# Will this change to a Trainium2 kernel pass its check?

The kernel runs 3 model parts in a row (vith, stable3, phimoe) on the 8 cores of one Trainium2 chip. It is written with Tile and Bass and kept as a source tree under src/, which a build step joins into one file. The check builds it, runs it in the instruction-level simulator with the race detector on, and compares the outputs with a reference. The source before the change passes.

## The change

~~~diff
--- a/src/phimoe/load.py
+++ b/src/phimoe/load.py
@@ -6,11 +6,11 @@
     return [Load(w, *((w[:, :, n * c.FF:(n + 1) * c.FF], rows_of(env.ins["phimoe_" + name][e, :, :])) for n, name in enumerate(("w_gate", "w_up"))))]
 def down(env):
     env.w_down3, loads = {}, []
-    rows = [env.ins["phimoe_w_down"][e, :, :].rearrange("(j m) d -> m j d", m=c.FT) for e in range(c.EXPERTS)]
+    rows = [env.ins["phimoe_w_down"][e, :, :].rearrange("(j m) d -> j m d", m=c.FT) for e in range(c.EXPERTS)]
     for n in range(4):
         for e in range(c.EXPERTS):
             w = env.w_down3[e, n] = env.place("phimoe.w_down", 4 * e + n)
-            loads.append(Load(w, *((w[64 * (m % 2):64 * (m % 2) + 64, m // 2, :], rows[e][m, :, n * 512:(n + 1) * 512]) for m in range(c.FT))))
+            loads.append(Load(w, *((w[64 * odd:64 * odd + 64, 0:4 - odd, :], rows[e][:, odd::2, n * 512:(n + 1) * 512]) for odd in range(2))))
     return loads
 def gates(env):
     g = env.gates = env.place("phimoe.gates")
--- a/src/schedule.py
+++ b/src/schedule.py
@@ -19,7 +19,7 @@
     env.arena = Arena(sbuf, psum, bufs, SBUF_BYTES)
     print("arena peak", env.arena.peak)
     env.stream, env.rank0, env.moves = Stream(env), Rank0(env), {}
-    env.x1, env.x1_parts, env.h2T_all, env.hidT, env.got, env.y0, env.got_mix, env.got3, env.w_in = {}, {}, {}, {}, {}, {}, {}, {}, {}
+    env.x1, env.x1_parts, env.h2T_all, env.hidT, env.got, env.y0, env.got_mix, env.got3, env.w_in, env.mixT = ({} for _ in range(10))
     with tc.manual_schedule(engines={PE, ACT, DVE, POOL}):
         begin(env)
         vith(env)
@@ -50,14 +50,13 @@
         ln2.clear(env, g)
     bias = fold.Bias(env, (attend.MIX, 0, 1)).steps()
     attn.run(env, bias[0:5])
-    for g in c.GROUPS:
-        oproj.begin(env, g)
+    oproj.begin(env, c.Z)
     for n in range(3):
         oproj.piece(env, c.Z, n)
+    oproj.begin(env, c.R)
     h2 = ln2.normalize(env, c.Z)
     oproj.piece(env, c.R, 0)
     ln2.turned(env, c.Z, h2)
-    down.open_exchanges(env, c.Z)
     ln2.keep(env, c.Z)
     oproj.piece(env, c.R, 1)
     oproj.piece(env, c.R, 2)
@@ -65,13 +64,15 @@
     for step in bias[5:]:
         step()
     warm.pe(env, 10, 2)
-    up.run(env, c.Z, [lambda: ln2.turned(env, c.R, h2), lambda: ln2.keep(env, c.R)], fold.weight_steps(env),
+    weights = fold.weight_steps(env)
+    up.run(env, c.Z, [lambda: ln2.turned(env, c.R, h2), lambda: ln2.keep(env, c.R)], weights[0:6],
            lambda last: env.stream.start(moe_load.up(env, 0), after=last))
+    down.open_exchanges(env, c.Z)
     lm_hand.open_exchanges(env)
     down.open_exchanges(env, c.R)
     layer.begin(env)
     sums = reduce.Reduce(env, c.Z, (0, 1, 2))
-    down.run(env, c.Z, [lambda m=m: sums.begin(m) for m in range(3)])
+    down.run(env, c.Z, [lambda m=m: sums.begin(m) for m in range(3)], weights[6:])
     up.run(env, c.R)
     moe.prepare(env)
     for m in range(3):
--- a/src/stable3/fold.py
+++ b/src/stable3/fold.py
@@ -3,7 +3,6 @@
 from src.common.env import F32
 from src.stable3 import config as c
 OP = mybir.AluOpType
-ACT = mybir.ActivationFunctionType
 STRIP = 32
 def columns(env):
     b = env.b_cols = env.place("stable3.b_cols")
@@ -30,6 +29,6 @@
     return [lambda k=k: _weight(env, k) for k in range(c.KT)]
 def _weight(env, k):
     lo, hi, gain = env.w_lo[:, :, k, :], env.w_hi[:, :, k, :], env.consts.column
-    env.nc.scalar.activation(lo, lo, ACT.Copy, scale=gain("stable3_g_a", k))
+    env.nc.vector.tensor_scalar_mul(lo, lo, gain("stable3_g_a", k))
     env.nc.vector.scalar_tensor_tensor(lo, hi, gain("stable3_g_a", c.KT + k), lo, op0=OP.mult, op1=OP.add)
 
--- a/src/vith/attn.py
+++ b/src/vith/attn.py
@@ -1,5 +1,5 @@
 from concourse import mybir
-from src.common import attend, mm, turn
+from src.common import attend, mm
 from src.common.env import BF16
 from src.common.exchange import Exchange
 from src.vith import config as c
@@ -37,29 +37,18 @@
         attend.weights(env, env.pT[self.g][:, first:first + n, j, :], ps[:], c.SCALE)
 class Mix:
     def __init__(self, env, g):
-        self.env, self.g, self.rows = env, g, {}
-        self.sendA, self.sendB = env.place(g.buf("mixA")), env.place(g.buf("mixB"))
+        self.env, self.g, self.rows = env, g, env.place(g.buf("mix"))
     def values(self, n):
         env, pT = self.env, self.env.pT[self.g]
-        ps = env.bank((attend.MIX, attend.SCORES[0])[n % 2], [128, c.HEADS, c.HD + 1], name="mix")
+        ps = env.bank((attend.MIX, *attend.SCORES[0:1], attend.SCORES[1])[n % 3], [128, c.HEADS, c.HD + 1], name="mix")
         for h in range(c.HEADS):
             mm.group(env, ps[:, h, :], [(pT[:, h, j, n * 128:(n + 1) * 128], env.v[:, j, h, :]) for j in range(c.TILES)])
-        rows = self.rows[n] = env.place("vith.mix", n % 3)
-        attend.divide(env, rows[:].rearrange("p (h e) -> p h e", h=c.HEADS), ps[:], c.HEADS, c.HD)
-    def turn(self, n):
-        env, rows = self.env, self.rows[n]
-        pA, pB = (env.bank(attend.SCORES[1] + x, [128, 128], BF16, "mixT") for x in range(2))
-        turn.block(env, pA[:], rows[:, 0:128])
-        turn.block(env, pB[0:32, :], rows[:, 128:160])
-        own = slice(16 * n, 16 * n + 16)
-        mm.copy(env, "act", self.sendA[:, :, own], pA[:].rearrange("p (s b) -> p s b", b=16))
-        mm.copy(env, "dve", self.sendB[:, :, own], pB[0:32, :].rearrange("p (s b) -> p s b", b=16))
+        attend.divide(env, self.rows[:, n, :].rearrange("p (h e) -> p h e", h=c.HEADS), ps[:], c.HEADS, c.HD)
     def send(self):
-        self.env.moves[self.g, "mix"].send(("rearrange", self.sendA, "R p S j -> S p R j", {}),
-                                           ("rearrange", self.sendB, "R (x b) S j -> S (R b) x j", {"b": 16}))
+        self.env.moves[self.g, "mix"].scatter(self.rows, "R (S b) i f -> S (i b) R f", b=16)
 def open_exchange(env, g):
-    env.got_mix[g] = env.place(g.buf("gotA")), env.place(g.buf("gotB"))
-    env.moves[g, "mix"] = Exchange(env, *env.got_mix[g])
+    env.got_mix[g] = env.place(g.buf("got_mix"))
+    env.moves[g, "mix"] = Exchange(env, env.got_mix[g])
 def run(env, fillers):
     env.pT = {}
     z0, z1, r = Unit(env, c.Z, (0,)), Unit(env, c.Z, (1,)), Unit(env, c.R, (0, 1))
@@ -76,19 +65,16 @@
     z.values(0)
     r.rows()
     z.values(1)
-    for n in range(4):
+    back[0]()
+    z.values(2)
+    back[1]()
+    z.values(3)
+    z.send()
+    for n in range(2, 6):
         back[n]()
-        z.turn(n)
-        if n < 2:
-            z.values(n + 2)
-    z.send()
-    back[4]()
-    back[5]()
     mm.load_table(env, ACT.Gelu_apprx_tanh)
     m = Mix(env, c.R)
     m.values(0)
     m.values(1)
-    m.turn(0)
-    m.turn(1)
     m.send()
 
--- a/src/vith/down.py
+++ b/src/vith/down.py
@@ -6,13 +6,16 @@
     env.got[g] = [env.place(g.buf("got"), m) for m in range(3)]
     for m, (_, width) in enumerate(c.cuts()):
         env.moves[g, "down", m] = Exchange(env, env.got[g][m][:, :, 0:width])
-def run(env, g, between=()):
+def run(env, g, between=(), fillers=()):
+    fillers = list(fillers)
     for m, (at, width) in enumerate(c.cuts()):
         part = env.place(g.buf("part"), m)
         for n in range(g.tiles):
             ps = env.bank(BANKS[(g.tiles * m + n) % 3], [128, width], name="down")
             mm.group(env, ps[:], [(env.hidT[g][:, f, n * 128:(n + 1) * 128], env.w_down[:, f, at:at + width]) for f in range(c.FT)])
             mm.copy(env, "act" if n % 2 else "dve", part[:, n, 0:width], ps[:])
+            if fillers:
+                fillers.pop(0)()
         env.moves[g, "down", m].scatter(part[:, :, 0:width], "R (S b) i d -> S (R b) i d", b=16)
         if m < len(between):
             between[m]()
--- a/src/vith/load.py
+++ b/src/vith/load.py
@@ -10,13 +10,11 @@
     loads.insert(3, Load(b, *((b[:, n * 160:(n + 1) * 160], env.ins["vith_b_" + x][:].unsqueeze(0)) for n, x in enumerate("qkv"))))
     return loads
 def rest(env):
-    w_o = env.ins["vith_w_o"][:, :].rearrange("(r f) d -> r f d", r=8)
-    A, B = env.w_oA, env.w_oB = env.place("vith.w_oA"), env.place("vith.w_oB")
+    w_o = env.w_o = env.place("vith.w_o")
     env.b_o, env.b_down = env.place("vith.b_o"), env.place("vith.b_down")
     env.w_up, env.w_down = env.place("vith.w_up"), env.place("vith.w_down")
     return [
-        Load(A, (A[:], w_o[:, 0:128, :].rearrange("r p d -> p r d"))),
-        Load(B, *((B[16 * r:16 * r + 16, :, :], w_o[r, 128:160, :].rearrange("(x b) d -> b x d", b=16)) for r in range(8))),
+        Load(w_o, (w_o[:], rows_of(env.ins["vith_w_o"]))),
         Load(env.b_o, (env.b_o[:], env.ins["vith_b_o"][:].unsqueeze(0))),
         Load(env.b_down, (env.b_down[:], env.ins["vith_b_down"][:].partition_broadcast(64))),
         Load(env.w_up, (env.w_up[:], rows_of(env.ins["vith_w_up"]))),
--- a/src/vith/oproj.py
+++ b/src/vith/oproj.py
@@ -1,13 +1,21 @@
+from src.common import mm, turn
+from src.common.env import BF16
 from src.vith import config as c
 def begin(env, g):
+    mixT, got = env.place(g.buf("mixT")), env.got_mix[g][:].rearrange("t r f -> t (r f)")
+    for half in range(2):
+        n = c.KT // 2
+        ps = env.bank(6 + half, [128, n, g.own], BF16, "mixT")
+        for k in range(n):
+            turn.block(env, ps[:, k, :], turn.features(got, c.KT, half * n + k))
+        mm.copy(env, "act" if half else "dve", mixT[:, half * n:half * n + n, :], ps[:])
+    env.mixT[g] = mixT
     env.x1[g] = [env.bank((0 if g is c.Z else 3) + n, [g.own, width], name="x1") for n, (_, width) in enumerate(c.cuts())]
 def piece(env, g, n):
-    nc, (gotA, gotB), (at, width) = env.nc, env.got_mix[g], c.cuts()[n]
+    nc, (at, width) = env.nc, c.cuts()[n]
     out, cols = env.x1[g][n][:], slice(at, at + width)
     nc.tensor.matmul(out, env.consts.ones[0:1, 0:g.own], env.b_o[:, cols], start=True, stop=False)
     nc.tensor.matmul(out, env.consts.ident[0:g.own, 0:g.own], env.x_own[g][:, cols], start=False, stop=False)
-    for r in range(8):
-        nc.tensor.matmul(out, gotA[:, r, :], env.w_oA[:, r, cols], start=False, stop=False)
-    for x in range(2):
-        nc.tensor.matmul(out, gotB[:, x, :], env.w_oB[:, x, cols], start=False, stop=x == 1)
+    for k in range(c.KT):
+        nc.tensor.matmul(out, env.mixT[g][:, k, :], env.w_o[:, k, cols], start=False, stop=k == c.KT - 1)
 
--- a/src/vith/plan.py
+++ b/src/vith/plan.py
@@ -10,9 +10,7 @@
     Buf("vith.qk", (P, 320), BF16, "vith.qkv", "vith.qkv", 3),
     Buf("vith.v", (P, c.TILES, c.HEADS, c.HD + 1), BF16, "vith.qkv", "vith.attn.r"),
     Buf("vith.qkT", (P, 4, c.TOKENS), BF16, "start", "vith.attn.r"),
-    Buf("vith.mix", (P, 160), BF16, "vith.attn.z", "vith.attn.r", 3),
-    Buf("vith.w_oA", (P, 8, c.DIM), BF16, "start", "vith.oproj.r"),
-    Buf("vith.w_oB", (P, 2, c.DIM), BF16, "start", "vith.oproj.r"),
+    Buf("vith.w_o", (P, c.KT, c.DIM), BF16, "start", "vith.oproj.r"),
     Buf("vith.b_o", (1, c.DIM), BF16, "start", "vith.oproj.r"),
     Buf("vith.b_down", (64, c.DIM), BF16, "start", "vith.up.z"),
     Buf("vith.w_up", (P, c.KT, c.FF), BF16, "start", "vith.up.r"),
@@ -25,10 +23,9 @@
     turned = at("ln2") if g is c.Z else "vith.up.z"
     return (
         Buf(g.buf("pT"), (P, c.HEADS, c.TILES, g.tokens), BF16, "vith.attn.z", at("attn")),
-        Buf(g.buf("mixA"), (P, 8, g.own), BF16, at("attn"), at("oproj")),
-        Buf(g.buf("mixB"), (32, 8, g.own), BF16, at("attn"), at("oproj")),
-        Buf(g.buf("gotA"), (P, 8, g.own), BF16, "start", at("oproj")),
-        Buf(g.buf("gotB"), (P, 2, g.own), BF16, "start", at("oproj")),
+        Buf(g.buf("mix"), (P, g.tiles, 160), BF16, at("attn"), at("oproj")),
+        Buf(g.buf("got_mix"), (g.own, 8, 160), BF16, "start", at("oproj")),
+        Buf(g.buf("mixT"), (P, c.KT, g.own), BF16, at("oproj"), at("oproj")),
         Buf(g.buf("x_own"), (g.own, c.DIM), BF16, "start", at("oproj")),
         Buf(g.buf("x1_hi"), (P, c.DIM), BF16, "vith.attn.z", at("reduce")),
         Buf(g.buf("x1_lo"), (P, c.DIM), BF16, "vith.attn.z", at("reduce")),
~~~

## Review

The change rewrites the mix exchange of vith, moves down.open_exchanges, shifts fold weights to the vector engine and merges w_down loads. What order of steps and engine setup does schedule.py give before the change?

~~~text
$ cat -n src/schedule.py | sed -n '1,80p'
1	import concourse.bass as bass
2	from concourse import mybir
3	from src.common import attend, consts, warm
4	from src.common.arena import Arena
5	from src.common.consts import Consts
6	from src.common.rank0 import Rank0
7	from src.common.stream import Stream
8	from src.phimoe import config as mc, hand as moe_hand, layer as moe, load as moe_load, plan as moe_plan, route
9	from src.stable3 import fold, hand as lm_hand, layer, load as lm_load, oproj as lm_oproj, plan as lm_plan, reduce as lm_reduce
10	from src.vith import attn, config as c, down, front, ln2, load, oproj, plan, reduce, up
11	PE, ACT, DVE, POOL = (getattr(mybir.EngineType, name) for name in ("PE", "Activation", "DVE", "Pool"))
12	SBUF_BYTES = 205 * 1024
13	def run(env, stack):
14	    tc, nc = env.tc, env.nc
15	    bufs = consts.BUFFERS + warm.BUFFERS + plan.BUFFERS + lm_plan.BUFFERS + moe_plan.BUFFERS
16	    sbuf = stack.enter_context(tc.tile_pool(name="arena", bufs=1))
17	    psum = stack.enter_context(tc.tile_pool(name="banks", bufs=1, space=bass.MemoryType.PSUM))
18	    env.small = stack.enter_context(tc.tile_pool(name="small", bufs=4))
19	    env.arena = Arena(sbuf, psum, bufs, SBUF_BYTES)
20	    print("arena peak", env.arena.peak)
21	    env.stream, env.rank0, env.moves = Stream(env), Rank0(env), {}
22	    env.x1, env.x1_parts, env.h2T_all, env.hidT, env.got, env.y0, env.got_mix, env.got3, env.w_in = {}, {}, {}, {}, {}, {}, {}, {}, {}
23	    with tc.manual_schedule(engines={PE, ACT, DVE, POOL}):
24	        begin(env)
25	        vith(env)
26	        stable3(env)
27	        phimoe(env)
28	def begin(env):
29	    env.consts = k = Consts(env)
30	    warm.begin(env)
31	    env.stream.start([k.columns_load(0)] + load.first(env) + [k.columns_load(1)] + lm_load.qkv(env) + load.rest(env) + lm_load.rest(env)
32	                     + moe_load.gates(env))
33	    load.own_rows(env)
34	    env.qkT = env.place("vith.qkT")
35	    attend.pad(env, env.qkT, 2)
36	    k.make_columns(0)
37	    warm.pe(env, 22, 7)
38	    front.begin(env)
39	def constants(env):
40	    env.consts.rest()
41	    env.consts.make_columns(1)
42	    fold.columns(env)
43	    for g in c.GROUPS:
44	        attn.open_exchange(env, g)
45	    route.constants(env)
46	def vith(env):
47	    front.run(env, constants)
48	    for g in c.GROUPS:
49	        ln2.open_exchanges(env, g)
50	        ln2.clear(env, g)
51	    bias = fold.Bias(env, (attend.MIX, 0, 1)).steps()
52	    attn.run(env, bias[0:5])
53	    for g in c.GROUPS:
54	        oproj.begin(env, g)
55	    for n in range(3):
56	        oproj.piece(env, c.Z, n)
57	    h2 = ln2.normalize(env, c.Z)
58	    oproj.piece(env, c.R, 0)
59	    ln2.turned(env, c.Z, h2)
60	    down.open_exchanges(env, c.Z)
61	    ln2.keep(env, c.Z)
62	    oproj.piece(env, c.R, 1)
63	    oproj.piece(env, c.R, 2)
64	    h2 = ln2.normalize(env, c.R)
65	    for step in bias[5:]:
66	        step()
67	    warm.pe(env, 10, 2)
68	    up.run(env, c.Z, [lambda: ln2.turned(env, c.R, h2), lambda: ln2.keep(env, c.R)], fold.weight_steps(env),
69	           lambda last: env.stream.start(moe_load.up(env, 0), after=last))
70	    lm_hand.open_exchanges(env)
71	    down.open_exchanges(env, c.R)
72	    layer.begin(env)
73	    sums = reduce.Reduce(env, c.Z, (0, 1, 2))
74	    down.run(env, c.Z, [lambda m=m: sums.begin(m) for m in range(3)])
75	    up.run(env, c.R)
76	    moe.prepare(env)
77	    for m in range(3):
78	        sums.finish(m)
79	    warm.pe(env, 8, 3)
80	    lm_hand.run(env, env.y0[c.Z][0:c.Z.own, :], (6, 7))
~~~

Schedule lines 1-80 show the calls of begin, vith, stable3 and phimoe and the steps of vith up to line 80; the body of stable3 is not in them. How does src/common/arena.py place buffers by first and last step, and which dependencies does it put between successive owners of the same bytes?

~~~text
$ cat -n src/common/arena.py | sed -n '1,63p'
1	import random
2	from dataclasses import dataclass
3	from concourse import mybir
4	from src.common import clock
5	BANK = 2048
6	GRAIN = 64
7	@dataclass(frozen=True)
8	class Buf:
9	    name: str
10	    shape: tuple
11	    dtype: object
12	    first: str
13	    last: str
14	    copies: int = 1
15	    @property
16	    def bytes(self):
17	        n = mybir.dt.size(self.dtype)
18	        for d in self.shape[1:]:
19	            n *= d
20	        return -(-n // GRAIN) * GRAIN
21	    @property
22	    def life(self):
23	        return clock.at(self.first), clock.at(self.last)
24	def _fit(bufs):
25	    placed, offsets = [], {}
26	    for b in bufs:
27	        size, (lo, hi) = b.bytes * b.copies, b.life
28	        assert lo <= hi, f"{b.name}: lives backwards"
29	        at = 0
30	        for o, n in sorted((o, n) for o, n, (s, e) in placed if s <= hi and lo <= e):
31	            if at + size <= o:
32	                break
33	            at = max(at, o + n)
34	        placed.append((at, size, (lo, hi)))
35	        offsets[b.name] = at
36	    return offsets, max(o + n for o, n, _ in placed)
37	def solve(bufs, limit):
38	    rng = random.Random(1)
39	    by_size = sorted(bufs, key=lambda b: (-b.bytes * b.copies, b.name))
40	    best = _fit(by_size)
41	    for _ in range(400):
42	        if best[1] <= limit:
43	            break
44	        best = min(best, _fit(sorted(by_size, key=lambda b: -b.bytes * b.copies * rng.uniform(0.5, 2))), key=lambda f: f[1])
45	    assert best[1] <= limit, f"the buffers need {best[1]} bytes of {limit}"
46	    return best
47	class Arena:
48	    def __init__(self, sbuf, psum, bufs, limit):
49	        self.sbuf, self.psum = sbuf, psum
50	        self.bufs = {b.name: b for b in bufs}
51	        assert len(self.bufs) == len(bufs), "two buffers of one name"
52	        self.offsets, self.peak = solve(bufs, limit)
53	        self.count = 0
54	    def place(self, name, copy=0):
55	        b = self.bufs[name]
56	        assert 0 <= copy < b.copies
57	        self.count += 1
58	        label = f"{name.replace('.', '_')}_{self.count}"
59	        return self.sbuf.tile(list(b.shape), b.dtype, name=label, tag=label, offset=self.offsets[name] + copy * b.bytes)
60	    def bank(self, first, shape, dtype, name="ps"):
61	        self.count += 1
62	        label = f"{name}_{self.count}"
63	        return self.psum.tile(list(shape), dtype, name=label, tag=label, offset=first * BANK)
~~~

arena.py places by closed clock intervals, pinning offsets only. Which lifetimes does src/vith/plan.py give mix, got and others beside w_o?

~~~text
$ cat -n src/vith/plan.py | sed -n '1,43p'
1	from src.common.arena import Buf
2	from src.common.env import BF16, P
3	from src.vith import config as c
4	ONCE = (
5	    Buf("vith.x", (P, c.DIM), BF16, "start", "vith.qkv", 6),
6	    Buf("vith.xn", (P, c.DIM), BF16, "vith.qkv", "vith.qkv", 4),
7	    Buf("vith.hT", (P, c.KT, c.TOKENS), BF16, "vith.qkv", "vith.qkv"),
8	    Buf("vith.w_qkv", (P, 3, c.KT, 160), BF16, "start", "vith.qkv"),
9	    Buf("vith.b_qkv", (1, c.QKV), BF16, "start", "vith.qkv"),
10	    Buf("vith.qk", (P, 320), BF16, "vith.qkv", "vith.qkv", 3),
11	    Buf("vith.v", (P, c.TILES, c.HEADS, c.HD + 1), BF16, "vith.qkv", "vith.attn.r"),
12	    Buf("vith.qkT", (P, 4, c.TOKENS), BF16, "start", "vith.attn.r"),
13	    Buf("vith.mix", (P, 160), BF16, "vith.attn.z", "vith.attn.r", 3),
14	    Buf("vith.w_oA", (P, 8, c.DIM), BF16, "start", "vith.oproj.r"),
15	    Buf("vith.w_oB", (P, 2, c.DIM), BF16, "start", "vith.oproj.r"),
16	    Buf("vith.b_o", (1, c.DIM), BF16, "start", "vith.oproj.r"),
17	    Buf("vith.b_down", (64, c.DIM), BF16, "start", "vith.up.z"),
18	    Buf("vith.w_up", (P, c.KT, c.FF), BF16, "start", "vith.up.r"),
19	    Buf("vith.w_down", (P, c.FT, c.DIM), BF16, "start", "vith.down.r"),
20	)
21	def _group(g):
22	    def at(stage):
23	        return "stable3.qkv" if (stage, g) == ("reduce", c.R) else f"vith.{stage}.{g.name}"
24	    last = "stable3.reduce" if g is c.Z else "phimoe.hand"
25	    turned = at("ln2") if g is c.Z else "vith.up.z"
26	    return (
27	        Buf(g.buf("pT"), (P, c.HEADS, c.TILES, g.tokens), BF16, "vith.attn.z", at("attn")),
28	        Buf(g.buf("mixA"), (P, 8, g.own), BF16, at("attn"), at("oproj")),
29	        Buf(g.buf("mixB"), (32, 8, g.own), BF16, at("attn"), at("oproj")),
30	        Buf(g.buf("gotA"), (P, 8, g.own), BF16, "start", at("oproj")),
31	        Buf(g.buf("gotB"), (P, 2, g.own), BF16, "start", at("oproj")),
32	        Buf(g.buf("x_own"), (g.own, c.DIM), BF16, "start", at("oproj")),
33	        Buf(g.buf("x1_hi"), (P, c.DIM), BF16, "vith.attn.z", at("reduce")),
34	        Buf(g.buf("x1_lo"), (P, c.DIM), BF16, "vith.attn.z", at("reduce")),
35	        Buf(g.buf("h2"), (g.own, c.DIM), BF16, at("ln2"), turned),
36	        Buf(g.buf("h2T"), (P, c.KT // 2, g.own), BF16, at("ln2"), turned, 2),
37	        Buf(g.buf("h2T_all"), (P, 8, c.KT // 2, g.own), BF16, "vith.attn.z", at("up"), 2),
38	        Buf(g.buf("hidT"), (P, c.FT, g.tokens), BF16, at("up"), at("down")),
39	        Buf(g.buf("part"), (P, g.tiles, 512), BF16, at("down"), at("reduce"), 3),
40	        Buf(g.buf("got"), (P, g.tiles, 512), BF16, "vith.ln2.z", at("reduce"), 3),
41	        Buf(g.buf("y0"), (P, c.DIM), BF16, "vith.ln2.r", last),
42	    )
43	BUFFERS = ONCE + _group(c.Z) + _group(c.R)
~~~

mixT.r is only vith.oproj.r, h2.z and h2T.z only vith.ln2.z. In which order does src/common/clock.py list the steps that lifetimes refer to, so that overlap of two buffers can be decided?

~~~text
$ cat -n src/common/clock.py | sed -n '1,11p'
1	STAGES = (
2	    "start",
3	    "vith.qkv", "vith.attn.z", "vith.attn.r",
4	    "vith.oproj.z", "vith.ln2.z", "vith.oproj.r", "vith.ln2.r",
5	    "vith.up.z", "vith.down.z", "vith.up.r", "vith.reduce.z", "stable3.hand", "vith.down.r",
6	    "stable3.qkv", "stable3.first", "stable3.attn", "phimoe.hand",
7	    "phimoe.up", "stable3.reduce", "phimoe.down", "phimoe.reduce",
8	    "end",
9	)
10	def at(stage):
11	    return STAGES.index(stage)
~~~

The clock puts vith.oproj.z, vith.ln2.z, vith.oproj.r in turn, so the bytes of mixT.r and of h2.z or h2T.z may coincide. What do turn.block and turn.features, which the new oproj.begin calls, do?

~~~text
$ grep -rnE . src/common/turn.py
1:def block(env, out, x):
2:    rows = x.shape[0]
3:    env.nc.tensor.transpose(out, x, env.consts.ident[:rows, :rows])
4:def features(x, tiles, k):
5:    return x.rearrange("t (p k) -> t k p", k=tiles)[:, k, :]
~~~

How do src/vith/ln2.py turned and normalize use h2, which the moved oproj.begin may now collide with?

~~~text
$ cat -n src/vith/ln2.py | sed -n '1,44p'
1	from src.common import mm, norm, turn
2	from src.common.env import BF16
3	from src.common.exchange import Exchange
4	from src.vith import config as c
5	def normalize(env, g):
6	    mean, rstd = norm.stats_of(env, [[x[:] for x in env.x1[g]]], c.EPS)
7	    h2 = env.place(g.buf("h2"))
8	    shift = norm.shift_of(env, mean, rstd)
9	    for n, (at, width) in enumerate(c.cuts()):
10	        out, x = h2[:, at:at + width], env.x1[g][n][:]
11	        if n == 0:
12	            norm.apply(env, "act", out, x, rstd, shift)
13	        else:
14	            norm.normalize(env, out, x, mean, rstd)
15	    return h2
16	def open_exchanges(env, g):
17	    env.h2T_all[g] = [env.place(g.buf("h2T_all"), x) for x in range(2)]
18	    for x in range(2):
19	        env.moves[g, "h2T", x] = Exchange(env, env.h2T_all[g][x])
20	def turned(env, g, h2):
21	    n = c.KT // 2
22	    for x in range(2):
23	        h2T = env.place(g.buf("h2T"), x)
24	        ps = [env.bank(bank, [128, n, g.own], BF16, "h2T") for bank in (6 if g is c.Z else 2, 7)]
25	        for k in range(n):
26	            turn.block(env, ps[k % 2][:, k, :], turn.features(h2, c.KT, n * x + k))
27	        for k in range(n):
28	            norm.gain_bias(env, "act" if k % 2 else "dve", h2T[:, k, :], ps[k % 2][:, k, :],
29	                           env.consts.column("vith_g_m", n * x + k), env.consts.column("vith_b_m", n * x + k))
30	        env.moves[g, "h2T", x].gather(h2T, "R p k j -> S p R k j")
31	def keep(env, g):
32	    hi, lo = env.x1_parts[g]
33	    for n, (at, width) in enumerate(c.cuts()):
34	        cols = (slice(0, g.own), slice(at, at + width))
35	        mm.copy(env, "act", hi[cols], env.x1[g][n][:])
36	        env.nc.vector.tensor_sub(lo[cols], env.x1[g][n][:], hi[cols])
37	    own = slice(0, g.own)
38	    env.nc.vector.tensor_add(lo[own, :], lo[own, :], env.b_down[own, :])
39	def clear(env, g):
40	    env.x1_parts[g] = env.place(g.buf("x1_hi")), env.place(g.buf("x1_lo"))
41	    for part in env.x1_parts[g]:
42	        for row in (32, 64):
43	            if row >= g.own:
44	                env.nc.gpsimd.memset(part[row:row * 2, :], 0.0)
~~~

The hazards are mixT.r, placed in schedule order before h2.z but declared for a later stage, the scatter shape, the w_down3 slices and the late weights. Which buffers does src/stable3 declare?

~~~text
$ grep -rnE 'Buf\(|^(P|CORES|TOKENS|FF|FT|KT|DIM|WIDTH|HEADS|HD|EXPERTS|OWN|QKV|[A-Z0-9_]+)(, [A-Z0-9_]+)* = ' src/stable3
src/stable3/config.py:1:TOKENS, DIM, HALF = 512, 2560, 1280
src/stable3/config.py:2:TILES, KT = 4, HALF // 128
src/stable3/config.py:3:HEADS, HD, ROPE = 4, 80, 10
src/stable3/config.py:4:WIDTH = HEADS * HD
src/stable3/config.py:5:EPS, SCALE = 1e-6, 0.111803399
src/stable3/config.py:6:OWN = 64
src/stable3/config.py:7:MIX = ((0, 128), (128, 128), (256, 64))
src/stable3/config.py:8:PT = (0, 512, 896, 1152, 1280)
src/stable3/hand.py:6:N = c.KT // 2
src/stable3/layer.py:5:ACT = mybir.ActivationFunctionType
src/stable3/layer.py:6:OUT = (4, 5, 6, 7)
src/stable3/attn.py:4:PAIR = 2
src/stable3/plan.py:4:BUFFERS = (
src/stable3/plan.py:5:    Buf("stable3.w_lo", (P, 3, c.KT, c.WIDTH), BF16, "start", "stable3.first"),
src/stable3/plan.py:6:    Buf("stable3.w_hi", (P, 3, c.KT, c.WIDTH), BF16, "start", "vith.down.z"),
src/stable3/plan.py:7:    Buf("stable3.b_cols", (P, 2 * c.KT, 32), BF16, "start", "vith.up.z"),
src/stable3/plan.py:8:    Buf("stable3.bias", (P, 3 * c.WIDTH), BF16, "start", "stable3.first"),
src/stable3/plan.py:9:    Buf("stable3.w_o", (P, 3, c.DIM), BF16, "start", "phimoe.hand"),
src/stable3/plan.py:10:    Buf("stable3.trig", (P, 2, c.TILES, c.ROPE), BF16, "start", "stable3.first"),
src/stable3/plan.py:11:    Buf("stable3.zn", (c.OWN, c.HALF), BF16, "stable3.hand", "stable3.hand"),
src/stable3/plan.py:12:    Buf("stable3.zT", (P, c.KT // 2, c.OWN), BF16, "stable3.hand", "stable3.hand", 2),
src/stable3/plan.py:13:    Buf("stable3.zT_all", (P, 8, c.KT // 2, c.OWN), BF16, "vith.up.z", "stable3.qkv", 2),
src/stable3/plan.py:14:    Buf("stable3.hT", (P, c.KT, P), BF16, "stable3.hand", "stable3.first", c.TILES),
src/stable3/plan.py:15:    Buf("stable3.qk", (P, 2 * c.HEADS, c.HD), BF16, "stable3.qkv", "stable3.first", 4),
src/stable3/plan.py:16:    Buf("stable3.turned", (P, 4, 2 * c.HEADS, c.ROPE), BF16, "stable3.qkv", "stable3.first", 2),
src/stable3/plan.py:17:    Buf("stable3.v", (P, c.TILES, c.HEADS, c.HD + 1), BF16, "vith.down.z", "stable3.attn"),
src/stable3/plan.py:18:    Buf("stable3.qkT", (P, 2 * c.HEADS, c.TOKENS), BF16, "vith.down.z", "stable3.attn"),
src/stable3/plan.py:19:    Buf("stable3.pT", (P, c.HEADS, c.PT[-1]), BF16, "stable3.first", "stable3.attn"),
src/stable3/plan.py:20:    Buf("stable3.mix", (P, c.WIDTH), BF16, "stable3.first", "stable3.attn", 2),
src/stable3/plan.py:21:    Buf("stable3.mixT", (P, 3, c.TOKENS), BF16, "vith.down.z", "phimoe.hand"),
src/stable3/plan.py:22:    Buf("stable3.part.0", (P, 2, c.DIM // 2), BF16, "stable3.first", "phimoe.hand", 2),
src/stable3/plan.py:23:    Buf("stable3.got.0", (P, 2, c.DIM // 2), BF16, "vith.up.r", "phimoe.hand", 2),
src/stable3/plan.py:24:    Buf("stable3.part.1", (P, 2, c.DIM // 2), BF16, "stable3.attn", "stable3.reduce", 2),
src/stable3/plan.py:25:    Buf("stable3.got.1", (P, 2, c.DIM // 2), BF16, "stable3.first", "stable3.reduce", 2),
src/stable3/plan.py:26:    Buf("stable3.y1.0", (P, c.DIM), BF16, "stable3.first", "phimoe.reduce"),
src/stable3/plan.py:27:    Buf("stable3.y1.1", (P, c.DIM), BF16, "stable3.reduce", "phimoe.reduce"),
src/stable3/fold.py:5:OP = mybir.AluOpType
src/stable3/fold.py:6:ACT = mybir.ActivationFunctionType
src/stable3/fold.py:7:STRIP = 32
src/stable3/oproj.py:4:CUTS = ((0, 512), (512, 512), (1024, 256))
~~~

w_hi lives until vith.down.z. Which buffers, sizes and constants does src/phimoe declare, on which the arena offsets of mixT.r, h2.z and h2T.z and the shape of w_down depend?

~~~text
$ grep -rnE 'Buf\(|^[A-Z0-9_]+(, [A-Z0-9_]+)* = ' src/phimoe
src/phimoe/config.py:1:TOKENS, DIM, KT = 256, 2048, 16
src/phimoe/config.py:2:EXPERTS, FF = 2, 448
src/phimoe/config.py:3:CHUNK, CHUNKS = 64, TOKENS // 64
src/phimoe/config.py:4:EPS = 1e-6
src/phimoe/config.py:5:OWN = 32
src/phimoe/config.py:6:FT = 7
src/phimoe/config.py:7:HALVES = 2
src/phimoe/config.py:8:HALF = DIM // HALVES
src/phimoe/expert.py:4:ACT = mybir.ActivationFunctionType
src/phimoe/route.py:5:OP = mybir.AluOpType
src/phimoe/route.py:6:AX = mybir.AxisListType
src/phimoe/route.py:7:GATE, MASK, POS, SLOT, TOTAL = range(5)
src/phimoe/plan.py:5:SLOTS = c.EXPERTS * c.CHUNK
src/phimoe/plan.py:6:BUFFERS = (
src/phimoe/plan.py:7:    Buf("phimoe.w_in.0", (P, c.KT, 2 * c.FF), BF16, "vith.up.z", "phimoe.up"),
src/phimoe/plan.py:8:    Buf("phimoe.w_in.1", (P, c.KT, 2 * c.FF), BF16, "stable3.first", "phimoe.up"),
src/phimoe/plan.py:9:    Buf("phimoe.w_down", (P, 4, c.DIM // 4), BF16, "phimoe.hand", "phimoe.down", 4 * c.EXPERTS),
src/phimoe/plan.py:10:    Buf("phimoe.gates", (P, 2, c.EXPERTS), BF16, "start", "phimoe.down"),
src/phimoe/plan.py:11:    Buf("phimoe.route", (P, 6, 2, c.EXPERTS), F32, "vith.up.z", "phimoe.down"),
src/phimoe/plan.py:12:    Buf("phimoe.upper", (P, P), BF16, "start", "vith.down.z"),
src/phimoe/plan.py:13:    Buf("phimoe.all_ones", (P, P), BF16, "start", "vith.down.z"),
src/phimoe/plan.py:14:    Buf("phimoe.iota", (P, c.CHUNK), F32, "start", "phimoe.down"),
src/phimoe/plan.py:15:    Buf("phimoe.sel", (P, 2, SLOTS), BF16, "vith.up.z", "phimoe.down", 2),
src/phimoe/plan.py:16:    Buf("phimoe.spread", (P, 2, SLOTS), BF16, "vith.up.z", "phimoe.down"),
src/phimoe/plan.py:17:    Buf("phimoe.back", (SLOTS, 2, P), BF16, "vith.up.z", "phimoe.down", 2),
src/phimoe/plan.py:18:    Buf("phimoe.flag", (1, 1), mybir.dt.int32, "vith.up.z", "phimoe.down"),
src/phimoe/plan.py:19:    Buf("phimoe.hn", (c.OWN, c.DIM), BF16, "phimoe.hand", "phimoe.hand"),
src/phimoe/plan.py:20:    Buf("phimoe.h_all", (P, 2, c.DIM), BF16, "stable3.first", "phimoe.down"),
src/phimoe/plan.py:21:    Buf("phimoe.hT", (P, c.KT, SLOTS), BF16, "phimoe.up", "phimoe.down"),
src/phimoe/plan.py:22:    Buf("phimoe.silu", (P, 4, c.CHUNK), F32, "phimoe.up", "phimoe.down", c.EXPERTS),
src/phimoe/plan.py:23:    Buf("phimoe.hid", (P, 4, c.CHUNK), BF16, "phimoe.up", "phimoe.down", 2 * c.EXPERTS),
src/phimoe/plan.py:24:    Buf("phimoe.y", (SLOTS, c.DIM), BF16, "phimoe.up", "phimoe.down"),
src/phimoe/plan.py:25:    Buf("phimoe.extra", (P, 2, c.DIM), BF16, "phimoe.up", "phimoe.down"),
src/phimoe/plan.py:26:    Buf("phimoe.part", (P, 2, c.HALF), BF16, "phimoe.down", "phimoe.reduce", c.HALVES),
src/phimoe/plan.py:27:    Buf("phimoe.got", (P, 2, c.HALF), BF16, "stable3.first", "phimoe.reduce", c.HALVES),
src/phimoe/plan.py:28:    Buf("phimoe.y2", (c.OWN, c.HALF), BF16, "phimoe.reduce", "phimoe.reduce", c.HALVES),
~~~

phimoe FT is 7, so the even and odd slices have 4 and 3 rows and fit. Which pages of docs describe pool.tile with an offset and its waits?

~~~text
$ grep -rnE 'offset=N|offset=[a-z0-9]+\)|pool\.tile\(.*offset|tile placed|placed tile|manual_schedule' docs
(library or docs, not printed)
~~~

The search pointed to docs/trainium-docs/programming-models/02-tile.md lines 29, 48 to 56 and 184 to 194 for tile offsets and fixed engine order. What do the lines from 46 on say of a read of an older tile after a newer one was written over it?

~~~text
$ cat -n docs/trainium-docs/programming-models/02-tile.md | sed -n '46,80p'
(library or docs, not printed)
~~~

02-tile.md line 48 says a first write waits for the last use of earlier-written tiles on its bytes; line 62 says the compile stops at a single instruction that has one tile to read and a second one to write where both share bytes. Does rows_of in src/vith/load.py put weight row p times ten plus k at partition p, column k, as turn.features does?

~~~text
$ cat -n src/vith/load.py | sed -n '1,32p'
1	from src.common.stream import Load
2	from src.vith import config as c
3	def rows_of(w):
4	    return w[:, :].rearrange("(p k) n -> p k n", p=128)
5	def first(env):
6	    env.x = [env.place("vith.x", i) for i in range(c.TILES)]
7	    loads = [Load(x, (x[:], env.ins["vith_x"][i * 128:(i + 1) * 128, :])) for i, x in enumerate(env.x)]
8	    w, b = env.w_qkv, env.b_qkv = env.place("vith.w_qkv"), env.place("vith.b_qkv")
9	    loads.insert(2, Load(w, *((w[:, n, :, :], rows_of(env.ins["vith_w_" + x])) for n, x in enumerate("qkv"))))
10	    loads.insert(3, Load(b, *((b[:, n * 160:(n + 1) * 160], env.ins["vith_b_" + x][:].unsqueeze(0)) for n, x in enumerate("qkv"))))
11	    return loads
12	def rest(env):
13	    w_o = env.ins["vith_w_o"][:, :].rearrange("(r f) d -> r f d", r=8)
14	    A, B = env.w_oA, env.w_oB = env.place("vith.w_oA"), env.place("vith.w_oB")
15	    env.b_o, env.b_down = env.place("vith.b_o"), env.place("vith.b_down")
16	    env.w_up, env.w_down = env.place("vith.w_up"), env.place("vith.w_down")
17	    return [
18	        Load(A, (A[:], w_o[:, 0:128, :].rearrange("r p d -> p r d"))),
19	        Load(B, *((B[16 * r:16 * r + 16, :, :], w_o[r, 128:160, :].rearrange("(x b) d -> b x d", b=16)) for r in range(8))),
20	        Load(env.b_o, (env.b_o[:], env.ins["vith_b_o"][:].unsqueeze(0))),
21	        Load(env.b_down, (env.b_down[:], env.ins["vith_b_down"][:].partition_broadcast(64))),
22	        Load(env.w_up, (env.w_up[:], rows_of(env.ins["vith_w_up"]))),
23	        Load(env.w_down, (env.w_down[:], rows_of(env.ins["vith_w_down"]))),
24	    ]
25	def own_rows(env):
26	    core = env.nc.sync.partition_id()
27	    rows = env.ins["vith_x"][:, :].rearrange("(i s b) d -> i s b d", s=8, b=16)
28	    env.x_own = {}
29	    for g in c.GROUPS:
30	        env.x_own[g] = env.place(g.buf("x_own"))
31	        for n in range(g.tiles):
32	            env.nc.sync.dma_start(out=env.x_own[g][16 * n:16 * n + 16, :], in_=rows[g.first + n, core, :, :])
~~~

rows_of at load.py line 4 matches turn.features. What weighs most is the early writing of mixT.r before h2 of Z under the fixed engine order. Does the check stop there?

## Verdict

1. The change adds mixT.r, declared vith.oproj.r only (plan.py); h2.z and h2T.z are declared vith.ln2.z only. arena.py line 30 lets disjoint stages share bytes.
2. In stage order ln2.z precedes oproj.r. In schedule.py oproj.begin(R) now writes mixT.r before ln2.normalize(Z) writes h2.z; its last readers are oproj.piece(R, 1) and piece(R, 2), after ln2.turned(Z). Before, the pieces of R read the mix from gotA and gotB, alive from start.
3. Apart from mixT.r, h2.z and h2T.z, the printed plans show the same buffers live at both stages. First fit therefore likely puts them in the same lowest gap. The arena's final order was not computed; the overlap is open but likely.
4. 02-tile.md line 48: a tile's first write waits for the last use of tiles written earlier on its bytes. If h2.z shares mixT.r's bytes, its first writes wait for piece(R, 2) on PE; PE's fixed order (schedule.py line 23) has turned(Z) first, whose transposes need h2. That is a cycle.
5. Closed: phimoe FT is 7, so slices of 4 and 3 rows fit; rows_of matches turn.features; w_hi lives through vith.down.z, covering weights[6:].
6. Open: the partition limits of the scatter "S (i b) R f" and the arena peak. They weigh less.
7. Likely result: deadlock.

Forecast: deadlock.

## The check

~~~text
tile_stack_vith_stable3_phimoe.py: 44 modules, 1483 lines
E   concourse.bass_interp.DeadlockException: Deadlock detected!
E   Tile phimoe_w_down_354_2970 (needed by I-5121, InstRemoteWaitInc from src/common/stream.py:12) is waiting for a slot of tag 'phimoe_w_down_354' (without tag= or offset=, a tile's tag is its name) of pool 'arena' (bufs=1); live tiles on the bytes of that tag's free slots: stable3_w_lo_16_127.
E   Tile phimoe_w_down_348_2964 (needed by I-5115, InstRemoteWaitInc from src/common/stream.py:12) is waiting for a slot of tag 'phimoe_w_down_348' (without tag= or offset=, a tile's tag is its name) of pool 'arena' (bufs=1); live tiles on the bytes of that tag's free slots: stable3_w_lo_16_127.
E   Tile phimoe_w_down_352_2968 (needed by I-5119, InstRemoteWaitInc from src/common/stream.py:12) is waiting for a slot of tag 'phimoe_w_down_352' (without tag= or offset=, a tile's tag is its name) of pool 'arena' (bufs=1); live tiles on the bytes of that tag's free slots: stable3_w_lo_16_127.
E   Tile phimoe_w_down_350_2966 (needed by I-5117, InstRemoteWaitInc from src/common/stream.py:12) is waiting for a slot of tag 'phimoe_w_down_350' (without tag= or offset=, a tile's tag is its name) of pool 'arena' (bufs=1); live tiles on the bytes of that tag's free slots: stable3_w_lo_16_127.
E   Tile vith_h2_z_144_981 (needed by I-986, InstTensorScalarPtr from src/common/norm.py:26) is waiting for a slot of tag 'vith_h2_z_144' (without tag= or offset=, a tile's tag is its name) of pool 'arena' (bufs=1); live tiles on the bytes of that tag's free slots: vith_mixT_r_138_954.
E   If tiles on the same bytes must be live at the same time, give one of them other bytes, for example with offset= or a larger ring window.
Core 0 deadlocked waiting for tile slot phimoe_w_down_354_2970 (space=SB, bytes=524288, tag=Some("phimoe_w_down_354_arena_95")) in I-5121
Core 0 deadlocked waiting for tile slot phimoe_w_down_348_2964 (space=SB, bytes=524288, tag=Some("phimoe_w_down_348_arena_95")) in I-5115
Core 0 deadlocked waiting for tile slot phimoe_w_down_352_2968 (space=SB, bytes=524288, tag=Some("phimoe_w_down_352_arena_95")) in I-5119
Core 0 deadlocked waiting for tile slot phimoe_w_down_350_2966 (space=SB, bytes=524288, tag=Some("phimoe_w_down_350_arena_95")) in I-5117
Core 0 deadlocked waiting for tile slot vith_h2_z_144_981 (space=SB, bytes=327680, tag=Some("vith_h2_z_144_arena_95")) in I-986
Core 0 deadlocked waiting for tile slot vith_h2_z_144_981 (space=SB, bytes=327680, tag=Some("vith_h2_z_144_arena_95")) in I-985
(cores stuck: [0]; every core's waits and its program are in check.log)
1 failed
~~~

## Finding the cause

The message names vith_h2_z_144 waiting on vith_mixT_r_138, as the review expected, and phimoe_w_down waiting on stable3_w_lo. Which other waits on mixT_r, h2_z, h2T_z or w_lo does check.log print?

~~~text
$ grep -rnE 'arena peak|mixT_r|h2_z|stable3_w_lo|h2T_z' check.log
16290:Core 0 deadlocked waiting for tile slot vith_h2_z_144_981 (space=SB, bytes=327680, tag=Some("vith_h2_z_144_arena_95")) in instruction I-986
16291:Core 0 deadlocked waiting for tile slot vith_h2_z_144_981 (space=SB, bytes=327680, tag=Some("vith_h2_z_144_arena_95")) in instruction I-985
18348:I-160:  SP DMACopy out=[sym_ap(stable3_w_lo_16_127)] in=[sym_ap(stable3_w_q)] queue=qSPDynamicHW mode=Copy oob_is_err=True cce_op=AluOpType.bypass single_packet=False ant_dge_precooked=True  update:S[load_1_10]+=16 layer=timed_kernel
18349:I-161:  SP DMACopy out=[sym_ap(stable3_w_lo_16_127)] in=[sym_ap(stable3_w_k)] queue=qSPDynamicHW mode=Copy oob_is_err=True cce_op=AluOpType.bypass single_packet=False ant_dge_precooked=True  update:S[load_1_10]+=16 layer=timed_kernel
18350:I-162:  SP DMACopy out=[sym_ap(stable3_w_lo_16_127)] in=[sym_ap(stable3_w_v)] queue=qSPDynamicHW mode=Copy oob_is_err=True cce_op=AluOpType.bypass single_packet=False ant_dge_precooked=True  update:S[load_1_10]+=16 layer=timed_kernel
21901:E   Tile phimoe_w_down_354_2970 (needed by I-5121, InstRemoteWaitInc from src/common/stream.py:12) is waiting for a slot of tag 'phimoe_w_down_354' (without tag= or offset=, a tile's tag is its name) of pool 'arena' (bufs=1); live tiles on the bytes of that tag's free slots: stable3_w_lo_16_127.
21902:E   Tile phimoe_w_down_348_2964 (needed by I-5115, InstRemoteWaitInc from src/common/stream.py:12) is waiting for a slot of tag 'phimoe_w_down_348' (without tag= or offset=, a tile's tag is its name) of pool 'arena' (bufs=1); live tiles on the bytes of that tag's free slots: stable3_w_lo_16_127.
21903:E   Tile phimoe_w_down_352_2968 (needed by I-5119, InstRemoteWaitInc from src/common/stream.py:12) is waiting for a slot of tag 'phimoe_w_down_352' (without tag= or offset=, a tile's tag is its name) of pool 'arena' (bufs=1); live tiles on the bytes of that tag's free slots: stable3_w_lo_16_127.
21904:E   Tile phimoe_w_down_350_2966 (needed by I-5117, InstRemoteWaitInc from src/common/stream.py:12) is waiting for a slot of tag 'phimoe_w_down_350' (without tag= or offset=, a tile's tag is its name) of pool 'arena' (bufs=1); live tiles on the bytes of that tag's free slots: stable3_w_lo_16_127.
21905:E   Tile vith_h2_z_144_981 (needed by I-986, InstTensorScalarPtr from src/common/norm.py:26) is waiting for a slot of tag 'vith_h2_z_144' (without tag= or offset=, a tile's tag is its name) of pool 'arena' (bufs=1); live tiles on the bytes of that tag's free slots: vith_mixT_r_138_954.
~~~

The listing shows I-985 and I-986 waiting on h2_z and no wait on h2T_z. Where does the changed src/schedule.py, from attn.run on, place oproj.begin of R, and at which line is the w_down load of phimoe started?

~~~text
$ cat -n src/schedule.py | sed -n '46,115p'
46	def vith(env):
47	    front.run(env, constants)
48	    for g in c.GROUPS:
49	        ln2.open_exchanges(env, g)
50	        ln2.clear(env, g)
51	    bias = fold.Bias(env, (attend.MIX, 0, 1)).steps()
52	    attn.run(env, bias[0:5])
53	    oproj.begin(env, c.Z)
54	    for n in range(3):
55	        oproj.piece(env, c.Z, n)
56	    oproj.begin(env, c.R)
57	    h2 = ln2.normalize(env, c.Z)
58	    oproj.piece(env, c.R, 0)
59	    ln2.turned(env, c.Z, h2)
60	    ln2.keep(env, c.Z)
61	    oproj.piece(env, c.R, 1)
62	    oproj.piece(env, c.R, 2)
63	    h2 = ln2.normalize(env, c.R)
64	    for step in bias[5:]:
65	        step()
66	    warm.pe(env, 10, 2)
67	    weights = fold.weight_steps(env)
68	    up.run(env, c.Z, [lambda: ln2.turned(env, c.R, h2), lambda: ln2.keep(env, c.R)], weights[0:6],
69	           lambda last: env.stream.start(moe_load.up(env, 0), after=last))
70	    down.open_exchanges(env, c.Z)
71	    lm_hand.open_exchanges(env)
72	    down.open_exchanges(env, c.R)
73	    layer.begin(env)
74	    sums = reduce.Reduce(env, c.Z, (0, 1, 2))
75	    down.run(env, c.Z, [lambda m=m: sums.begin(m) for m in range(3)], weights[6:])
76	    up.run(env, c.R)
77	    moe.prepare(env)
78	    for m in range(3):
79	        sums.finish(m)
80	    warm.pe(env, 8, 3)
81	    lm_hand.run(env, env.y0[c.Z][0:c.Z.own, :], (6, 7))
82	    down.run(env, c.R)
83	    warm.pe(env, 8, 6)
84	def stable3(env):
85	    moe.load_flag(env)
86	    for half in range(2):
87	        lm_oproj.open_exchanges(env, half)
88	    moe_hand.open_exchange(env)
89	    moe.open_exchanges(env)
90	    lm_reduce.begin(env)
91	    env.rank0.publish(env.outs[0], env.y0[c.Z][0:c.Z.own, :], 2, 4)
92	    last = layer.first_half(env, reduce.Reduce(env, c.R, (6, 7, 6)).all)
93	    env.stream.start(moe_load.up(env, 1), after=last)
94	    env.rank0.store()
95	    layer.second_half(env)
96	    warm.pe(env, 10, 2)
97	    lm_reduce.run(env, env.y0[c.Z], 0, (0, 1, 2, 3))
98	    parts = [layer.second_oproj(env, 0)]
99	    moe_hand.run(env)
100	    parts.append(layer.second_oproj(env, 1))
101	    for side, part in enumerate(parts):
102	        lm_oproj.send(env, 1, side, part)
103	    env.rank0.publish(env.outs[0], env.y0[c.R][0:c.R.own, :], 0, 2)
104	    env.rank0.publish(env.outs[1], env.y1[0][0:32, :], 0, 2)
105	    env.rank0.store()
106	def phimoe(env):
107	    warm.pe(env, 20, 0)
108	    moe.first(env, lambda last: env.stream.start(moe_load.down(env), after=last))
109	    moe.run(env)
110	    lm_reduce.run(env, env.y0[c.Z], 1, (4, 5, 6, 7))
111	    env.rank0.publish(env.outs[1], env.y1[1][0:32, :], 2, 2)
112	    env.rank0.store()
113	    for half in range(mc.HALVES):
114	        env.rank0.publish(env.outs[2], moe.reduce(env, half), 0, 2, half * mc.HALF)
115	    env.rank0.store()
~~~

The changed schedule begins R's oproj on line 56, before normalize of Z on line 57, and starts the w_down load on line 108. How do the lines of _group in the changed src/vith/plan.py state the lifetime of mixT?

~~~text
$ cat -n src/vith/plan.py | sed -n '18,41p'
18	)
19	def _group(g):
20	    def at(stage):
21	        return "stable3.qkv" if (stage, g) == ("reduce", c.R) else f"vith.{stage}.{g.name}"
22	    last = "stable3.reduce" if g is c.Z else "phimoe.hand"
23	    turned = at("ln2") if g is c.Z else "vith.up.z"
24	    return (
25	        Buf(g.buf("pT"), (P, c.HEADS, c.TILES, g.tokens), BF16, "vith.attn.z", at("attn")),
26	        Buf(g.buf("mix"), (P, g.tiles, 160), BF16, at("attn"), at("oproj")),
27	        Buf(g.buf("got_mix"), (g.own, 8, 160), BF16, "start", at("oproj")),
28	        Buf(g.buf("mixT"), (P, c.KT, g.own), BF16, at("oproj"), at("oproj")),
29	        Buf(g.buf("x_own"), (g.own, c.DIM), BF16, "start", at("oproj")),
30	        Buf(g.buf("x1_hi"), (P, c.DIM), BF16, "vith.attn.z", at("reduce")),
31	        Buf(g.buf("x1_lo"), (P, c.DIM), BF16, "vith.attn.z", at("reduce")),
32	        Buf(g.buf("h2"), (g.own, c.DIM), BF16, at("ln2"), turned),
33	        Buf(g.buf("h2T"), (P, c.KT // 2, g.own), BF16, at("ln2"), turned, 2),
34	        Buf(g.buf("h2T_all"), (P, 8, c.KT // 2, g.own), BF16, "vith.attn.z", at("up"), 2),
35	        Buf(g.buf("hidT"), (P, c.FT, g.tokens), BF16, at("up"), at("down")),
36	        Buf(g.buf("part"), (P, g.tiles, 512), BF16, at("down"), at("reduce"), 3),
37	        Buf(g.buf("got"), (P, g.tiles, 512), BF16, "vith.ln2.z", at("reduce"), 3),
38	        Buf(g.buf("y0"), (P, c.DIM), BF16, "vith.ln2.r", last),
39	    )
40	BUFFERS = ONCE + _group(c.Z) + _group(c.R)
~~~

The log shows waits I-985 and I-986 on h2_z alone among the h2 names; schedule lines 56 to 62 show R's begin ahead of normalize of Z and its last pieces after. Does an earlier first stage for mixT.r end the cycle?

The build message says vith_h2_z_144 waits for a slot held by live vith_mixT_r_138. plan.py line 28 declares mixT.r for vith.oproj.r only, line 32 declares h2.z for vith.ln2.z only, so arena.py line 30 lets them share bytes. But schedule.py line 56, set by the change, writes mixT.r before line 57 writes h2.z. The first writes of h2.z (I-985 on ACT, I-986 on DVE) wait for the last reads of mixT.r in piece(R, 1) and piece(R, 2), lines 61 and 62; on PE these stand behind the transposes of turned(Z), line 59, which read h2.z. That is a cycle. The phimoe_w_down waits on stable3_w_lo are likely its consequence, since w_lo's later readers cannot run.

~~~diff
--- a/src/vith/plan.py
+++ b/src/vith/plan.py
@@ -25,7 +25,7 @@
         Buf(g.buf("pT"), (P, c.HEADS, c.TILES, g.tokens), BF16, "vith.attn.z", at("attn")),
         Buf(g.buf("mix"), (P, g.tiles, 160), BF16, at("attn"), at("oproj")),
         Buf(g.buf("got_mix"), (g.own, 8, 160), BF16, "start", at("oproj")),
-        Buf(g.buf("mixT"), (P, c.KT, g.own), BF16, at("oproj"), at("oproj")),
+        Buf(g.buf("mixT"), (P, c.KT, g.own), BF16, "vith.oproj.z", at("oproj")),
         Buf(g.buf("x_own"), (g.own, c.DIM), BF16, "start", at("oproj")),
         Buf(g.buf("x1_hi"), (P, c.DIM), BF16, "vith.attn.z", at("reduce")),
         Buf(g.buf("x1_lo"), (P, c.DIM), BF16, "vith.attn.z", at("reduce")),
~~~

With mixT.r declared from vith.oproj.z to vith.oproj.r, its interval contains vith.ln2.z, so the arena keeps it off h2.z and h2T.z. The scheduler should then find no cycle, and the kernel will likely pass; a new packing of the arena is the remaining risk.

~~~text
tile_stack_vith_stable3_phimoe.py: 44 modules, 1483 lines
Relative error of output 0 in the simulator: 3.467e-03
Relative error of output 1 in the simulator: 5.079e-03
Relative error of output 2 in the simulator: 6.134e-03
1 passed
~~~

## Why

In src/vith/plan.py the change declared mixT.r for vith.oproj.r alone and left h2.z at vith.ln2.z alone, so the arena could give them common bytes. But src/schedule.py wrote mixT.r in oproj.begin(R) before ln2.normalize(Z) wrote h2.z. The first writes of h2.z waited for mixT.r's last reads in piece(R, 1) and piece(R, 2), which stand on PE behind the transposes of turned(Z) that read h2.z. The build named h2.z waiting on live mixT.r. With mixT.r starting at vith.oproj.z, the one edit, the check passed; the phimoe_w_down waits on stable3_w_lo were not isolated, but went with it.

In these runs the build failed with mixT.r written ahead of h2.z but declared for a later stage alone, and held with its interval covering h2.z's stage or, before the change, with no mixT.r.

Read before the verdict: src/schedule.py:1-80, src/common/arena.py:1-63, src/vith/plan.py:1-43, src/common/clock.py:1-11, src/vith/ln2.py:1-44, docs/trainium-docs/programming-models/02-tile.md:46-80, src/vith/load.py:1-32.
